# Will this change to a Trainium2 kernel pass its check?

The kernel runs 3 model parts in a row (bertb, ebf, cerebras) on the 8 cores of one Trainium2 chip. It is written with Tile and Bass and kept as a source tree under src/, which a build step joins into one file. The check builds it, runs it in the instruction-level simulator with the race detector on, and compares the outputs with a reference. The source before the change passes.

## The change

~~~diff
--- a/src/bertb/attend_order.py
+++ b/src/bertb/attend_order.py
@@ -1,7 +1,6 @@
 from src.bertb import attend, project
 from src.bertb.attend import CHUNKS, N_KEY
 from src.bertb.config import SEG0, T
-from src.common import tables
 PIECES = [(c, u, piece) for c in range(len(CHUNKS)) for u in range(len(attend.units(c))) for piece in range(3)]
 EARLY = 18
 VALUES = [(c, i) for c in range(3) for i in range(project.CHUNKS[c][1] // 128)]
@@ -26,7 +25,6 @@
     nc.tensor.wait_ge(s.act, n.act)
     nc.tensor.wait_ge(s.dve, n.dve)
     nc.tensor.wait_ge(s.pool, 12)
-    tables.load(k, tables.LOG_EXP)
     nc.scalar.wait_ge(s.pe, n.pe)
     nc.vector.wait_ge(s.pe, n.pe)
     for edge in (slice(SEG0 - 4, SEG0), slice(T, T + 8)):
--- a/src/bertb/load.py
+++ b/src/bertb/load.py
@@ -2,13 +2,13 @@
 from src.bertb.config import D, SEG0, SEGS, WIN
 from src.bertb.plan import B_DOWN, B_O, PE_OUT
 def first(k):
-    load(k, k.nc.sync, 0, ("x0", "wk"))
-    load(k, k.nc.scalar, 1, ("x1", "wk", "wq", "x3", "wv"))
+    load(k, k.nc.sync, 0, ("x1", "wk"))
+    load(k, k.nc.scalar, 1, ("x0", "wk", "wq", "x2", "wv"))
     k.nc.sync.wait_ge(k.s.dve, 1)
     for i, name in enumerate("kqv"):
         b = bass.AP(k.ins[f"bertb_b_{name}"], 0, [[192, 1], [1, 192]])
         k.nc.sync.dma_start(out=k.t["rows0"][0:1, 192 * i : 192 * i + 192], in_=b).then_inc(k.s.first["row"], 16)
-    load(k, k.nc.sync, 0, ("wq", "x2", "x4", "wv"))
+    load(k, k.nc.sync, 0, ("wq", "x3", "x4", "wv"))
 def load(k, engine, half, names):
     tiles = k.ins["bertb_x"][:, :].rearrange("(t p) d -> p t d", p=128)
     for name in names:
--- a/src/bertb/plan.py
+++ b/src/bertb/plan.py
@@ -21,6 +21,7 @@
         ("gm_bm", [120, 2, D], BF16, 70208),
         ("pm", [128, 12], F32, 73280),
         ("nm", [128, 16], BF16, 73344),
+        ("bkq", [128, 3], F32, 73376),
         ("y0a", [128, 384], BF16, 73568),
         ("y0b", [120, D], BF16, 75104),
     ]
@@ -41,7 +42,7 @@
         ("tmp1", [120, D], F32, 29952),
     ]
     return A.table(arena, A.WORK, A.END, first + over_xs + ffn)
-PE_PROJECT, PE_ATTEND, PE_VEC, PE_OUT, PE_NORM, PE_UP, PE_DOWN, PE_END = 1, 17, 20, 23, 25, 29, 53, 58
+PE_PROJECT, PE_ATTEND, PE_VEC, PE_OUT, PE_NORM, PE_UP, PE_DOWN, PE_END = 1, 18, 21, 24, 26, 30, 54, 59
 ATT = {"sc": 48, "mx": 48, "nm": 16, "rw": 16, "rc": 5, "st": 50, "ex": 50, "av": 50, "mv": 5}
 B_KQV, B_O, B_DOWN = 0, 576, 1344
 def units(ins):
--- a/src/bertb/project.py
+++ b/src/bertb/project.py
@@ -1,10 +1,12 @@
 from concourse import bass
 from src.bertb.config import HALF, HEAD, SEG0, T
 from src.bertb.plan import B_KQV, PE_ATTEND
-from src.common.mm import accumulate
-from src.common.types import ACT, ALU
+from src.common import tables
+from src.common.mm import accumulate, warm
+from src.common.tally import Tally
+from src.common.types import ACT, ALU, U32
 CHUNKS = ((0, 512), (512, 512), (1024, 256))
-SELECT = 8
+ON_ACT = (1, 3, 5, 7)
 def frames(k, n):
     nc, s, t = k.nc, k.s, k.t
     nc.gpsimd.wait_ge(s.pool, n.pool)
@@ -17,67 +19,79 @@
     for name in ("ka", "kb"):
         nc.gpsimd.memset(t[name][64:65, :], 1.0).then_inc(s.pool, 1)
     return n._replace(pool=n.pool + 8)
-def select(k, n):
-    nc, s, par = k.nc, k.s, k.t["par"]
-    rows = k.t["rows0"][0:1, B_KQV : B_KQV + 576].rearrange("p (i c) -> p i c", i=3)
-    nc.vector.wait_ge(s.first["row"], 48)
-    nc.vector.wait_ge(s.dve, n.dve)
-    for i, (w, p) in enumerate([(rows, 1)] + [(k.t["wkqv"][:, i], 128) for i in range(3)]):
-        if i:
-            nc.vector.wait_ge(s.first["w" + "kqv"[i - 1]], 32)
-        nc.vector.tensor_scalar(w[:, :, 0:64], w[:, :, 0:64], par[0:p, 1:2], None, ALU.mult).then_inc(s.dve, 1)
-        nc.vector.wait_ge(s.dve, n.dve + 2 * i + 1)
-        nc.vector.scalar_tensor_tensor(w[:, :, 0:64], w[:, :, 128:192], par[0:p, 0:1], w[:, :, 0:64], ALU.mult, ALU.add).then_inc(s.dve, 1)
-def transposes(k, n, lo, hi):
-    nc, s, t = k.nc, k.s, k.t
-    for i in range(lo, hi):
-        bank = i % 4
-        nc.tensor.wait_ge(s.first[f"x{i // 2}"], 16)
-        if i >= 4:
-            nc.tensor.wait_ge(s.act if i % 2 else s.dve, (n.act if i % 2 else n.dve) + evacs(i - 4))
-        for c in range(6):
-            op = nc.tensor.transpose(k.arena.bank16(bank, 128, 128, 128 * c), t["xs"][:, i, 128 * c : 128 * c + 128], t["ident"][:])
-        op.then_inc(s.pe, 1)
-        src = k.arena.bank16(bank, 128, 768).rearrange("p (c q) -> p c q", c=6)
-        dst = t["xT"][:, :, 128 * i : 128 * i + 128]
-        pe = n.pe + i + 2 * (i // 4) + 1
-        if i % 2:
-            nc.scalar.wait_ge(s.pe, pe)
-            nc.scalar.copy(dst, src).then_inc(s.act, 1)
-        else:
-            nc.vector.wait_ge(s.pe, pe)
-            nc.vector.tensor_copy(dst, src).then_inc(s.dve, 1)
-def evacs(i):
-    return i // 2 + 1 + 2 * (i // 4) + (SELECT if i % 2 == 0 and i >= 4 else 0)
-def chunk(k, n, c):
-    nc, s, t = k.nc, k.s, k.t
+def emit(k, n):
+    y = Tally(k, n)
+    tables.load(k, tables.LOG_EXP)
+    k.nc.tensor.wait_ge(k.s.pool, 4)
+    warm(k, 6, 5)
+    tiles = {}
+    for i in range(4):
+        tile(k, y, tiles, i)
+    heads = {"row": select(k, y, k.t["rows0"][0:1, B_KQV : B_KQV + 576].rearrange("p (i c) -> p i c", i=3), ("row", 48))}
+    heads["k"] = select(k, y, k.t["wkqv"][:, 0], ("wk", 32))
+    biases(k, y, heads["row"])
+    heads["q"] = select(k, y, k.t["wkqv"][:, 1], ("wq", 32))
+    chunk(k, y, tiles, 0, 0, heads["k"])
+    chunk(k, y, tiles, 0, 1, heads["q"])
+    for i in range(4, 10):
+        tile(k, y, tiles, i)
+    chunk(k, y, tiles, 1, 0)
+    select(k, y, k.t["wkqv"][:, 2], ("wv", 32))
+    chunk(k, y, tiles, 1, 1)
+    chunk(k, y, tiles, 2, 0)
+    chunk(k, y, tiles, 2, 1)
+    assert y.n.pe == PE_ATTEND
+    return y.n
+def select(k, y, w, arrived):
+    rows, i, _ = w.shape
+    k.nc.vector.wait_ge(k.s.first[arrived[0]], arrived[1])
+    mask = k.t["par"][0:rows, 0:1].bitcast(U32).unsqueeze(1).broadcast_to([rows, i, 64])
+    y.wait(k.nc.vector, ("dve", y.n.dve))
+    return y.up("dve", k.nc.vector.copy_predicated(w[:, :, 0:64], mask, w[:, :, 128:192]))
+def biases(k, y, row):
+    nc, t = k.nc, k.t
+    y.wait(nc.tensor, row)
+    for j in range(2):
+        op = nc.tensor.matmul(
+            k.arena.bank(7, 128, 1, j), t["rows0"][:, B_KQV + 192 * j : B_KQV + 192 * j + 128], t["ones"][:, 0:1], start=True, stop=True
+        )
+    y.wait(nc.vector, y.up("pe", op))
+    y.up("dve", nc.vector.tensor_copy(t["bkq"][:, 0:2], k.arena.bank(7, 128, 2)))
+    y.up("dve", nc.vector.tensor_scalar(t["bkq"][:, 2:3], k.arena.bank(7, 128, 1, 1), 0.125, None, ALU.mult))
+def tile(k, y, tiles, i):
+    nc, t = k.nc, k.t
+    bank = i % 4
+    nc.tensor.wait_ge(k.s.first[f"x{i // 2}"], 16)
+    if i >= 4:
+        y.wait(nc.tensor, tiles[i - 4])
+    for c in range(6):
+        op = nc.tensor.transpose(k.arena.bank16(bank, 128, 128, 128 * c), t["xs"][:, i, 128 * c : 128 * c + 128], t["ident"][:])
+    there = y.up("pe", op)
+    src = k.arena.bank16(bank, 128, 768).rearrange("p (c q) -> p c q", c=6)
+    dst = t["xT"][:, :, 128 * i : 128 * i + 128]
+    if i in ON_ACT:
+        y.wait(nc.scalar, there)
+        tiles[i] = y.up("act", nc.scalar.copy(dst, src))
+    else:
+        y.wait(nc.vector, there)
+        tiles[i] = y.up("dve", nc.vector.tensor_copy(dst, src))
+def chunk(k, y, tiles, c, j, weights=None):
+    nc, t = k.nc, k.t
     lo, size = CHUNKS[c]
-    done = min(4 * c + 4, 10)
-    for j in range(2):
-        g = 2 * c + j
-        if c == 0:
-            nc.tensor.wait_ge(s.dve, n.dve + 2 + 4 + 2 * j)
-        if j == 0:
-            nc.tensor.wait_ge(s.act, n.act + done // 2 + g)
-            nc.tensor.wait_ge(s.dve, n.dve + done // 2 + g + (SELECT if c else 0))
-        ps = k.arena.bank(4 + g % 4, 128, size)
-        accumulate(nc, ps, [(t["wkqv"][:, j, i, 0:128], t["xT"][:, i, lo : lo + size]) for i in range(6)], stop=False)
-        bias = t["rows0"][:, B_KQV + 192 * j : B_KQV + 192 * j + 128]
-        accumulate(nc, ps, [(bias, t["ones"][:, 0:size])], start=False).then_inc(s.pe, 1)
-        nc.vector.wait_ge(s.pe, n.pe + done + g + 1)
-        nc.scalar.wait_ge(s.pe, n.pe + done + g + 1)
-        a, b = (t["ka"], t["kb"]) if j == 0 else (t["qa"], t["qbn"])
-        scale = 0.125 if j else 1.0
-        nc.vector.tensor_scalar(a[0:64, lo : lo + size], ps[0:64], scale, None, ALU.mult).then_inc(s.dve, 1)
-        nc.scalar.activation(out=b[0:64, lo : lo + size], in_=ps[64:128], func=ACT.Copy, scale=scale).then_inc(s.act, 1)
-def emit(k, n):
-    k.nc.tensor.wait_ge(k.s.pool, 4)
-    for c in range(3):
-        transposes(k, n, 4 * c, min(4 * c + 4, 10))
-        if c == 0:
-            select(k, n._replace(dve=n.dve + 2))
-        chunk(k, n, c)
-    return n._replace(pe=n.pe + 16, act=n.act + 11, dve=n.dve + 11 + SELECT)
+    g = 2 * c + j
+    y.wait(nc.tensor, *[tiles[i] for i in range(lo // 128, (lo + size) // 128)], *([weights] if weights else []))
+    if g >= 4:
+        y.wait(nc.tensor, *tiles["out"][g - 4])
+    ps = k.arena.bank(4 + g % 4, 128, size)
+    there = y.up("pe", accumulate(nc, ps, [(t["wkqv"][:, j, i, 0:128], t["xT"][:, i, lo : lo + size]) for i in range(6)]))
+    y.wait(nc.vector, there)
+    y.wait(nc.scalar, there)
+    bias, a, b = t["bkq"], (t["ka"], t["qa"])[j][0:64, lo : lo + size], (t["kb"], t["qbn"])[j][0:64, lo : lo + size]
+    second = (0.125, ALU.mult) if j else (None, ALU.bypass)
+    out = [y.up("dve", nc.vector.tensor_scalar(a, ps[0:64], bias[0:64, j : j + 1], second[0], ALU.add, second[1]))]
+    scale = 0.125 if j else 1.0
+    out.append(y.up("act", nc.scalar.activation(out=b, in_=ps[64:128], func=ACT.Identity, bias=bias[64:128, 2 * j : 2 * j + 1], scale=scale)))
+    tiles.setdefault("out", []).append(out)
 def values(k, n, c, i):
     nc, s, t = k.nc, k.s, k.t
     lo, size = CHUNKS[c]
--- /dev/null
+++ b/src/common/tally.py
@@ -0,0 +1,16 @@
+class Tally:
+    def __init__(self, k, n):
+        self.s, self.n = k.s, n
+    def up(self, name, op):
+        self.n = self.n._replace(**{name: getattr(self.n, name) + 1})
+        op.then_inc(getattr(self.s, name), 1)
+        return name, getattr(self.n, name)
+    def wait(self, engine, *marks):
+        last = {}
+        for name, count in marks:
+            last[name] = max(count, last.get(name, 0))
+        for name, count in last.items():
+            engine.wait_ge(getattr(self.s, name), count)
+    def sem(self, mark):
+        return getattr(self.s, mark[0]), mark[1]
+
~~~

## Review

The change rewrites src/bertb/project.py around a running counter, adds a tile named bkq at 73376, shifts the PE marks and moves an activation table load. What does the file before the change look like, and which waits and increments does it hold?

~~~text
$ cat -n src/bertb/project.py | sed -n '1,80p'
1	from concourse import bass
2	from src.bertb.config import HALF, HEAD, SEG0, T
3	from src.bertb.plan import B_KQV, PE_ATTEND
4	from src.common.mm import accumulate
5	from src.common.types import ACT, ALU
6	CHUNKS = ((0, 512), (512, 512), (1024, 256))
7	SELECT = 8
8	def frames(k, n):
9	    nc, s, t = k.nc, k.s, k.t
10	    nc.gpsimd.wait_ge(s.pool, n.pool)
11	    for name in ("qa", "ka", "kb", "qb"):
12	        nc.gpsimd.memset(t[name][64:128, :], 0.0).then_inc(s.pool, 1)
13	    nc.gpsimd.wait_ge(s.pool, n.pool + 4)
14	    for head in range(2):
15	        nc.gpsimd.memset(t["vab"][:, :, head, HEAD:], 1.0).then_inc(s.pool, 1)
16	    nc.gpsimd.wait_ge(s.pool, n.pool + 6)
17	    for name in ("ka", "kb"):
18	        nc.gpsimd.memset(t[name][64:65, :], 1.0).then_inc(s.pool, 1)
19	    return n._replace(pool=n.pool + 8)
20	def select(k, n):
21	    nc, s, par = k.nc, k.s, k.t["par"]
22	    rows = k.t["rows0"][0:1, B_KQV : B_KQV + 576].rearrange("p (i c) -> p i c", i=3)
23	    nc.vector.wait_ge(s.first["row"], 48)
24	    nc.vector.wait_ge(s.dve, n.dve)
25	    for i, (w, p) in enumerate([(rows, 1)] + [(k.t["wkqv"][:, i], 128) for i in range(3)]):
26	        if i:
27	            nc.vector.wait_ge(s.first["w" + "kqv"[i - 1]], 32)
28	        nc.vector.tensor_scalar(w[:, :, 0:64], w[:, :, 0:64], par[0:p, 1:2], None, ALU.mult).then_inc(s.dve, 1)
29	        nc.vector.wait_ge(s.dve, n.dve + 2 * i + 1)
30	        nc.vector.scalar_tensor_tensor(w[:, :, 0:64], w[:, :, 128:192], par[0:p, 0:1], w[:, :, 0:64], ALU.mult, ALU.add).then_inc(s.dve, 1)
31	def transposes(k, n, lo, hi):
32	    nc, s, t = k.nc, k.s, k.t
33	    for i in range(lo, hi):
34	        bank = i % 4
35	        nc.tensor.wait_ge(s.first[f"x{i // 2}"], 16)
36	        if i >= 4:
37	            nc.tensor.wait_ge(s.act if i % 2 else s.dve, (n.act if i % 2 else n.dve) + evacs(i - 4))
38	        for c in range(6):
39	            op = nc.tensor.transpose(k.arena.bank16(bank, 128, 128, 128 * c), t["xs"][:, i, 128 * c : 128 * c + 128], t["ident"][:])
40	        op.then_inc(s.pe, 1)
41	        src = k.arena.bank16(bank, 128, 768).rearrange("p (c q) -> p c q", c=6)
42	        dst = t["xT"][:, :, 128 * i : 128 * i + 128]
43	        pe = n.pe + i + 2 * (i // 4) + 1
44	        if i % 2:
45	            nc.scalar.wait_ge(s.pe, pe)
46	            nc.scalar.copy(dst, src).then_inc(s.act, 1)
47	        else:
48	            nc.vector.wait_ge(s.pe, pe)
49	            nc.vector.tensor_copy(dst, src).then_inc(s.dve, 1)
50	def evacs(i):
51	    return i // 2 + 1 + 2 * (i // 4) + (SELECT if i % 2 == 0 and i >= 4 else 0)
52	def chunk(k, n, c):
53	    nc, s, t = k.nc, k.s, k.t
54	    lo, size = CHUNKS[c]
55	    done = min(4 * c + 4, 10)
56	    for j in range(2):
57	        g = 2 * c + j
58	        if c == 0:
59	            nc.tensor.wait_ge(s.dve, n.dve + 2 + 4 + 2 * j)
60	        if j == 0:
61	            nc.tensor.wait_ge(s.act, n.act + done // 2 + g)
62	            nc.tensor.wait_ge(s.dve, n.dve + done // 2 + g + (SELECT if c else 0))
63	        ps = k.arena.bank(4 + g % 4, 128, size)
64	        accumulate(nc, ps, [(t["wkqv"][:, j, i, 0:128], t["xT"][:, i, lo : lo + size]) for i in range(6)], stop=False)
65	        bias = t["rows0"][:, B_KQV + 192 * j : B_KQV + 192 * j + 128]
66	        accumulate(nc, ps, [(bias, t["ones"][:, 0:size])], start=False).then_inc(s.pe, 1)
67	        nc.vector.wait_ge(s.pe, n.pe + done + g + 1)
68	        nc.scalar.wait_ge(s.pe, n.pe + done + g + 1)
69	        a, b = (t["ka"], t["kb"]) if j == 0 else (t["qa"], t["qbn"])
70	        scale = 0.125 if j else 1.0
71	        nc.vector.tensor_scalar(a[0:64, lo : lo + size], ps[0:64], scale, None, ALU.mult).then_inc(s.dve, 1)
72	        nc.scalar.activation(out=b[0:64, lo : lo + size], in_=ps[64:128], func=ACT.Copy, scale=scale).then_inc(s.act, 1)
73	def emit(k, n):
74	    k.nc.tensor.wait_ge(k.s.pool, 4)
75	    for c in range(3):
76	        transposes(k, n, 4 * c, min(4 * c + 4, 10))
77	        if c == 0:
78	            select(k, n._replace(dve=n.dve + 2))
79	        chunk(k, n, c)
80	    return n._replace(pe=n.pe + 16, act=n.act + 11, dve=n.dve + 11 + SELECT)
~~~

The old file gave PE mark 17 from the one increment before it, ten transposes and six chunks, and the bias came from rows0 inside the matmul group. In the new code the ScalarE activation of chunk(0,0) reads bkq, written by VectorE, behind a PE wait only. Which definitions and uses of PE_ marks, tables, warm, par and rows0 exist in src?

~~~text
$ grep -rnE 'PE_(PROJECT|ATTEND|END|OUT|VEC)|tables\.|def (warm|accumulate|load)|"par"|rows0|attend_order|project\.|attend\.emit' src
src/ebf/norm_in.py:9:    norm.stats(nc, s, n.dve, n.pool, halves(x), t["stat"], LOC, 16, EPS, t["par"], shift=False)
src/ebf/hand.py:13:    norm.stats(nc, s, n.dve, n.pool, halves(x), t["stat"], m, 0, EPS, t["par"], shift=False)
src/ebf/mlp.py:11:    norm.stats(nc, s, n.dve, n.pool, x, t["stat"], OWN, 0, EPS, t["par"], shift=False)
src/ebf/merge.py:41:        nc.vector.tensor_scalar(t["pairT"][:, :, edge], t["pairT"][:, :, edge], t["par"][:, side : side + 1], None, ALU.mult).then_inc(s.dve, 1)
src/ebf/merge.py:65:    tables.load(k, tables.SILU)
src/ebf/gate.py:52:    nc.gpsimd.tensor_tensor(t["var_g"][:, 1:2], t["var_g"][:, 0:1], t["par"][0:LOC, 4:5], ALU.pow).then_inc(s.pool, 1)
src/ebf/gate.py:75:        nc.vector.tensor_scalar(t["uT"][:, :, edge], t["uT"][:, :, edge], t["par"][:, side : side + 1], None, ALU.mult).then_inc(s.dve, 1)
src/ebf/plan.py:7:PE_NORM = before.PE_END
src/ebf/plan.py:12:PE_ATTEND = PE_SCALE + 1
src/ebf/plan.py:13:PE_PROJECT = PE_ATTEND + 6
src/ebf/plan.py:14:PE_MERGE = PE_PROJECT + 9
src/ebf/plan.py:19:PE_END = PE_HAND + 2
src/ebf/plan.py:70:        return Unit(f"ebf_bias{b}", [LOC, 6, D], parts[0:2], PE_ATTEND + 2 + 4 * b, parts[2])
src/ebf/plan.py:80:        out.append(Unit(f"ebf_out{b}", [128, 6, D], by_chunks(rows("out", D * b, D * b + D), 3), PE_PROJECT + 3))
src/ebf/attend.py:68:    tables.load(k, tables.LOG_EXP)
src/schedule.py:2:from src.bertb import attend_order, ffn, load, mix, norms, output, project
src/schedule.py:62:    n = project.frames(k, n)
src/schedule.py:63:    n = project.emit(k, n)
src/schedule.py:64:    n = project.half_of_b(k, n)
src/schedule.py:65:    n = attend_order.emit(k, n)
src/schedule.py:76:    stream.load(nc, s, [u for u in k.u.values() if 0 < u.after <= ebf_plan.PE_PROJECT])
src/schedule.py:90:    n = ebf_project.keys_values(k, n)
src/schedule.py:91:    ebf_project.send(k, n)
src/schedule.py:93:    n = norms.norm_m0(k, n, bertb_plan.PE_END)
src/schedule.py:96:    n = ebf_project.queries(k, n)
src/schedule.py:102:    n = ebf_attend.emit(k, n)
src/schedule.py:106:    stream.load(k.nc, k.s, [u for u in k.u.values() if u.after > ebf_plan.PE_PROJECT])
src/schedule.py:132:    n = cer_project.emit(k, n)
src/schedule.py:133:    n = cer_attend.emit(k, n)
src/common/mm.py:1:def accumulate(nc, out, pairs, start=True, stop=True, after=None):
src/common/mm.py:7:def warm(k, bank, n):
src/common/stream.py:28:def load(nc, s, units):
src/common/tables.py:4:def load(k, name):
src/common/consts.py:13:            ("par", [128, 8], F32, 3840),
src/common/consts.py:20:def load_id(nc, s, t):
src/common/consts.py:23:    nc.vector.memset(t["rows0"][:], 0.0).then_inc(s.dve, 1)
src/common/consts.py:26:    nc.vector.memset(t["par"][:, 4:5], -0.5).then_inc(s.dve, 1)
src/common/consts.py:34:    par, row, bit = t["par"], t["id_row"], t["bit"]
src/common/sems.py:18:FIRST = ("pid", "wk", "wq", "wv", "x0", "x1", "x2", "x3", "x4", "vec", "row", "rows0", "xpad", "own", "bcast", "bcast0", "pbpad", "row1", "row2", "vec2", "xs2", "ebf_bias0", "ebf_bias1")
src/common/vec.py:18:def load(nc, s, ins, rows):
(82 lines in all)
~~~

The waits of lines 1 to 80 of the old project.py are known. Which tiles lie around byte 73376, where bkq is placed, according to src/bertb/plan.py?

~~~text
$ cat -n src/bertb/plan.py | sed -n '1,75p'
1	from concourse import bass
2	from src.bertb.config import D, HALF, LOC, T, WIDE
3	from src.common import arena as A
4	from src.common.stream import Unit, by_chunks
5	from src.common.types import BF16, F32
6	PAD = T + 8
7	def tensors(arena):
8	    first = [
9	        ("xs", [128, 10, D], BF16, 0),
10	        ("xT", [128, 6, PAD], BF16, 15360),
11	        ("wkqv", [128, 3, 6, 192], BF16, 30816),
12	        ("ka", [128, T], BF16, 42336),
13	        ("kb", [128, T], BF16, 44896),
14	        ("qa", [128, T], BF16, 47456),
15	        ("qbn", [64, PAD], BF16, 50016),
16	        ("qb", [128, 8 * HALF], BF16, 52608),
17	        ("vab", [128, 10, 2, 128], BF16, 54080),
18	        ("recv", [128, 8, WIDE], BF16, 59200),
19	        ("rows0", [128, 2112], BF16, 62272),
20	        ("own", [120, 2, D], BF16, 67136),
21	        ("gm_bm", [120, 2, D], BF16, 70208),
22	        ("pm", [128, 12], F32, 73280),
23	        ("nm", [128, 16], BF16, 73344),
24	        ("y0a", [128, 384], BF16, 73568),
25	        ("y0b", [120, D], BF16, 75104),
26	    ]
27	    over_xs = [
28	        ("pt", [128, 4, 512], BF16, 0),
29	        ("mixa", [64, PAD], BF16, 4096),
30	        ("send", [128, 8, LOC], BF16, 6688),
31	        ("rinv", [64, 512], F32, 9632),
32	        ("kept", [64, 2, 480], F32, 11680),
33	    ]
34	    ffn = [
35	        ("zhat0", [128, 384], BF16, 15392),
36	        ("zhat1", [120, D], BF16, 16896),
37	        ("x1T", [128, 6, WIDE], BF16, 18432),
38	        ("hidT", [128, 24, WIDE], BF16, 20736),
39	        ("tmp0", [128, 384], F32, 15392),
40	        ("gm_bm0", [128, 2, 384], BF16, 33024),
41	        ("tmp1", [120, D], F32, 29952),
42	    ]
43	    return A.table(arena, A.WORK, A.END, first + over_xs + ffn)
44	PE_PROJECT, PE_ATTEND, PE_VEC, PE_OUT, PE_NORM, PE_UP, PE_DOWN, PE_END = 1, 17, 20, 23, 25, 29, 53, 58
45	ATT = {"sc": 48, "mx": 48, "nm": 16, "rw": 16, "rc": 5, "st": 50, "ex": 50, "av": 50, "mv": 5}
46	B_KQV, B_O, B_DOWN = 0, 576, 1344
47	def units(ins):
48	    wo, up, down = ins["bertb_w_o"], ins["bertb_w_up"], ins["bertb_w_down"]
49	    lo, hi = slice(0, 64), slice(64, 128)
50	    out = []
51	    for h in range(2):
52	        a = bass.AP(wo, 128 * h * D, [[D, 64], [192 * D, 4], [1, D]])
53	        b = bass.AP(wo, 64 * D, [[D, 64], [192 * D, 4], [1, D]])
54	        out.append(Unit(f"bertb_wo{h}", [128, 4, D], [(lo, a), (hi, b)], PE_NORM))
55	    for b in range(4):
56	        src = up[:, 768 * b : 768 * b + 768].rearrange("(k p) n -> p k n", p=128)
57	        out.append(Unit(f"bertb_up{b}", [128, 6, 768], by_chunks(src, 3), PE_UP + 6 * b + 6))
58	    for b in range(4):
59	        src = down[768 * b : 768 * b + 768, :].rearrange("(k p) n -> p k n", p=128)
60	        out.append(Unit(f"bertb_down{b}", [128, 6, D], by_chunks(src, 3), PE_DOWN + b + 2))
61	    return out
~~~

In src/bertb/plan.py nm starts at 73344 with 16 BF16 values, 32 bytes, so bkq at 73376 starts right behind it and its 12 bytes end at 73388, before y0a at 73568. Which order of phases and which initial counts does src/schedule.py hand to project.emit?

~~~text
$ cat -n src/schedule.py | sed -n '1,75p'
1	from contextlib import ExitStack
2	from src.bertb import attend_order, ffn, load, mix, norms, output, project
3	from src.bertb import plan as bertb_plan
4	from src.cerebras import attend as cer_attend
5	from src.cerebras import fold
6	from src.cerebras import load as cer_load
7	from src.cerebras import mlp as cer_mlp
8	from src.cerebras import out as cer_out
9	from src.cerebras import output as cer_output
10	from src.cerebras import plan as cer_plan
11	from src.cerebras import project as cer_project
12	from src.common import arena as A
13	from src.common import consts, exchange, sems, stream, vec
14	from src.common.kernel import Kernel
15	from src.common.types import BF16, Counts
16	from src.ebf import attend as ebf_attend
17	from src.ebf import gate, hand, merge, mlp, norm_in, taps
18	from src.ebf import load as ebf_load
19	from src.ebf import output as ebf_output
20	from src.ebf import plan as ebf_plan
21	from src.ebf import project as ebf_project
22	def run(tc, ins, outs):
23	    nc = tc.nc
24	    with ExitStack() as stack:
25	        arena = A.Arena(nc, stack)
26	        t = consts.tensors(arena) | bertb_plan.tensors(arena) | ebf_plan.tensors(arena)
27	        early, late = t | cer_plan.early(arena), cer_plan.tensors(arena)
28	        t = early | late
29	        shapes = {"y0": [1280, 768], "y1": [768, 768], "y1_all": [256, 768], "xpad": [264, 768], "pbpad": [12, ebf_plan.PB]}
30	        dram = {name: nc.dram_tensor(f"{name}_rows", shape, BF16) for name, shape in shapes.items()}
31	        k = Kernel(nc, sems.alloc(tc), t, {}, arena, ins, dram)
32	        d0, d1 = k.s.done
33	        first = [x[:] for x in early.values()] + [arena.psum[:]] + [dram[x][:] for x in ("y1", "y1_all", "xpad", "pbpad")]
34	        with tc.tile_critical(name="bertb_ebf", done={(d0, 1): [dram["y0"][:]], (d0, 2): first}):
35	            first_loads(k)
36	            pid = nc.sync.partition_id()
37	            k.u.update(stream.place(arena, bertb_plan.units(ins) + ebf_plan.units(ins, dram["pbpad"], pid) + cer_plan.units(ins, pid)))
38	            first += [u.tensor[:] for u in k.u.values()]
39	            n = bertb(k, pid)
40	            n = ebf(k, n, pid)
41	        store(nc, tc, pid, [(outs[0][:, :], dram["y0"][:, :])])
42	        last = [x[:] for name, x in late.items() if name != "y2_all0"] + [t[name][:] for name in cer_plan.FROM_BEFORE]
43	        last += [u.tensor[:] for u in k.u.values() if u.name.startswith("cerebras")] + [arena.psum[:], dram["y1_all"][:]]
44	        with tc.tile_critical(name="cerebras", done={(d1, 1): [dram["y1"][:]], (d1, 2): [t["y2_all0"][:]], (d1, 3): last}):
45	            cerebras(k, n, pid)
46	        pairs = [(outs[2][128 * i : 128 * i + 128, :], t[f"y2_all{i}"][:]) for i in range(2)]
47	        store(nc, tc, pid, [(outs[1][:, :], dram["y1"][:, :])] + pairs)
48	def first_loads(k):
49	    consts.load_id(k.nc, k.s, k.t)
50	    load.first(k)
51	def bertb(k, pid):
52	    nc, s, t = k.nc, k.s, k.t
53	    n = consts.emit(nc, s, Counts(), k.arena, t)
54	    early = [u for u in k.u.values() if not u.after]
55	    stream.load(nc, s, early[:6])
56	    load.rows_sync(k)
57	    load.own_sync(k, pid)
58	    stream.load(nc, s, early[6:])
59	    vec.load(nc, s, k.ins, t["vec_rows"])
60	    cer_load.columns(k, pid)
61	    ebf_load.position_bias(k)
62	    n = project.frames(k, n)
63	    n = project.emit(k, n)
64	    n = project.half_of_b(k, n)
65	    n = attend_order.emit(k, n)
66	    n = ffn.pads(k, n)
67	    n = mix.send_segs(k, n)
68	    n = mix.send_rest(k, n)
69	    padded = n.pool
70	    n = ffn.zero_rows(k, n)
71	    load.late_sync(k)
72	    ebf_load.rows(k, n.pool)
73	    ffn.residual(k)
74	    n = vec.transpose(nc, s, n, k.arena, t["vec_rows"], t["ident"], t["vec"], 4)
75	    n = ffn.project(k, n, padded)
~~~

The layout near bkq was settled within the table of bertb. What do src/common/consts.py's lines write into par, rows0, ones and ident, by which engine, and at which counts?

~~~text
$ cat -n src/common/consts.py | sed -n '1,75p'
1	from concourse import bass
2	from src.common import arena as A
3	from src.common.types import ALU, BF16, F32, U32
4	def tensors(arena):
5	    return A.table(
6	        arena, A.CONST, A.DIAG,
7	        [
8	            ("ident", [128, 128], BF16, 0),
9	            ("flip", [128, 128], BF16, 256),
10	            ("ones", [128, 512], BF16, 512),
11	            ("vec", [128, 384], F32, 1536),
12	            ("vec_rows", [128, 3, 128], BF16, 3072),
13	            ("par", [128, 8], F32, 3840),
14	            ("pid", [128, 1], U32, 3872),
15	            ("id_row", [128, 2], BF16, 3904),
16	            ("bit", [128, 1], U32, 3936),
17	            ("stat", [128, 32], F32, 3968),
18	        ],
19	    )
20	def load_id(nc, s, t):
21	    nc.sync.dma_start(out=t["pid"][0:1], in_=bass.AP(nc.partition_id_tensor, 0, [[1, 1], [1, 1]])).then_inc(s.first["pid"], 16)
22	def emit(nc, s, n, arena, t):
23	    nc.vector.memset(t["rows0"][:], 0.0).then_inc(s.dve, 1)
24	    nc.vector.memset(t["vec_rows"][:], 0.0).then_inc(s.dve, 1)
25	    nc.vector.memset(t["ones"][:], 1.0).then_inc(s.dve, 1)
26	    nc.vector.memset(t["par"][:, 4:5], -0.5).then_inc(s.dve, 1)
27	    nc.gpsimd.memset(t["ident"][:], 0.0).then_inc(s.pool, 1)
28	    nc.gpsimd.memset(t["flip"][:], 0.0).then_inc(s.pool, 1)
29	    nc.gpsimd.wait_ge(s.pool, n.pool + 2)
30	    for name, base, step, width in (("ident", 0, -1, 128), ("flip", -119, 1, 128)):
31	        nc.gpsimd.affine_select(
32	            out=t[name][:], in_=t[name][:], compare_op=ALU.not_equal, fill=1.0, base=base, pattern=[[step, width]], channel_multiplier=1
33	        ).then_inc(s.pool, 1)
34	    par, row, bit = t["par"], t["id_row"], t["bit"]
35	    nc.vector.wait_ge(s.first["pid"], 16)
36	    nc.vector.tensor_copy(row[0:1, 0:1], t["pid"][0:1]).then_inc(s.dve, 1)
37	    nc.vector.tensor_scalar(bit[0:1], t["pid"][0:1], 1, None, ALU.bitwise_and).then_inc(s.dve, 1)
38	    nc.vector.wait_ge(s.dve, n.dve + 6)
39	    nc.vector.tensor_copy(row[0:1, 1:2], bit[0:1]).then_inc(s.dve, 1)
40	    nc.tensor.wait_ge(s.dve, n.dve + 7)
41	    index = arena.bank(7, 128, 2)
42	    nc.tensor.matmul(index, t["ones"][0:1, 0:128], row[0:1, :], start=True, stop=True).then_inc(s.pe, 1)
43	    nc.vector.wait_ge(s.pe, n.pe + 1)
44	    nc.vector.tensor_copy(par[:, 0:1], index[:, 1:2]).then_inc(s.dve, 1)
45	    nc.vector.tensor_scalar(par[:, 1:2], index[:, 1:2], -1.0, 1.0, ALU.mult, ALU.add).then_inc(s.dve, 1)
46	    nc.vector.tensor_scalar(par[:, 2:3], index[:, 0:1], 0.5, None, ALU.is_gt).then_inc(s.dve, 1)
47	    nc.vector.tensor_scalar(par[:, 3:4], index[:, 0:1], 6.5, None, ALU.is_lt).then_inc(s.dve, 1)
48	    return n._replace(pe=n.pe + 1, pool=n.pool + 4, dve=n.dve + 11)
~~~

The other tables may place tiles at bytes 73376 to 73388. Which offsets of tiles near 73 thousand, or stream offsets, occur in src?

~~~text
$ grep -rnE ', (7[0-9]{4}|6[5-9][0-9]{3})\)|^(WORK|END|DIAG|CONST)|WORK|A\.END' src
src/ebf/plan.py:23:    diagonals = A.table(arena, A.DIAG, A.WORK, [("dg7", [128, 12, 7, 128], BF16, 0), ("dg3", [128, 12, 3, 128], BF16, 21504)])
src/ebf/plan.py:25:        arena, A.WORK, A.END,
src/ebf/plan.py:40:            ("ones_f", [128, 128], F32, 74592),
src/ebf/plan.py:51:            ("x2", [OWN, D], BF16, 65792),
src/ebf/plan.py:52:            ("xhat2", [OWN, D], BF16, 67328),
src/ebf/plan.py:53:            ("h2T", [128, 6, OWN], BF16, 68864),
src/ebf/plan.py:58:            ("sel", [LOC, 128], BF16, 74336),
src/ebf/plan.py:59:            ("ha_own", [128, 6, 128], BF16, 68672),
src/common/arena.py:5:CONST = BASE + N_SLOT * SLOT
src/common/arena.py:6:CONST_BYTES = 4096
src/common/arena.py:7:DIAG = CONST + CONST_BYTES
src/common/arena.py:8:DIAG_BYTES = 30720
src/common/arena.py:9:WORK = DIAG + DIAG_BYTES
src/common/arena.py:10:END = 229344
src/cerebras/mlp.py:14:END = {"pe": 24, "act": 26, "dve": 22, "pool": 4}
src/cerebras/plan.py:17:        arena, A.WORK, A.END,
src/cerebras/plan.py:26:        arena, A.WORK, A.END,
src/bertb/plan.py:20:        ("own", [120, 2, D], BF16, 67136),
src/bertb/plan.py:21:        ("gm_bm", [120, 2, D], BF16, 70208),
src/bertb/plan.py:22:        ("pm", [128, 12], F32, 73280),
src/bertb/plan.py:23:        ("nm", [128, 16], BF16, 73344),
src/bertb/plan.py:24:        ("y0a", [128, 384], BF16, 73568),
src/bertb/plan.py:25:        ("y0b", [120, D], BF16, 75104),
src/bertb/plan.py:43:    return A.table(arena, A.WORK, A.END, first + over_xs + ffn)
~~~

bkq carries marks 16 and 17 on the dve semaphore: 11 from consts.py line 48, tiles 0 and 2, row, k, then two bias copies. TensorE in chunk(0,0) waits for dve mark 15 and the act marks of tiles 1 and 3. Which library lines name the race detector itself and its ordering rule?

~~~text
$ grep -rnE '[Rr]ace detector|RaceDetector|race_detector|happens-before|vector clock' lib/concourse
(library or docs, not printed)
~~~

The grep showed an ebf table on A.WORK in src/ebf/plan.py. Does any ebf tile that is written during the bertb projection cover bytes 73376 to 73388?

~~~text
$ cat -n src/ebf/plan.py | sed -n '20,66p'
20	B_V, B_MERGE, B_DOWN = 0, 768, 1536
21	PB = 1552
22	def tensors(arena):
23	    diagonals = A.table(arena, A.DIAG, A.WORK, [("dg7", [128, 12, 7, 128], BF16, 0), ("dg3", [128, 12, 3, 128], BF16, 21504)])
24	    return diagonals | A.table(
25	        arena, A.WORK, A.END,
26	        [
27	            ("rows1", [128, 2304], BF16, 0),
28	            ("mixn", [128, D], BF16, 4608),
29	            ("mixT1", [128, 6, LOC], BF16, 6144),
30	            ("aT", [128, 12, LOC], BF16, 9632),
31	            ("uT", [128, 12, LOC], BF16, 12512),
32	            ("cT", [128, 12, LOC], BF16, 15392),
33	            ("sq", [128, 12, LOC], BF16, 18272),
34	            ("mean_g", [128, LOC], F32, 21152),
35	            ("var_g", [LOC, 2], F32, 21632),
36	            ("diag_g", [LOC, LOC], F32, 27840),
37	            ("gated", [128, 12, MID], BF16, 22112),
38	            ("pairT", [128, 12, MID], BF16, 24576),
39	            ("mT", [128, 12, 128], BF16, 15392),
40	            ("ones_f", [128, 128], F32, 74592),
41	            ("prob", [128, 2, D], BF16, 29344),
42	            ("probT", [128, 2, 6, 128], BF16, 32416),
43	            ("key_all", [128, 8, 6, OWN], BF16, 35648),
44	            ("value_all", [128, 6, D], BF16, 44864),
45	            ("xhat", [LOC, D], BF16, 54080),
46	            ("haT", [128, 6, LOC], BF16, 55616),
47	            ("hgT", [128, 6, LOC], BF16, 57056),
48	            ("key_own", [128, 6, OWN], BF16, 58496),
49	            ("value_own", [OWN, D], BF16, 59648),
50	            ("qT", [128, 6, 128], BF16, 61184),
51	            ("x2", [OWN, D], BF16, 65792),
52	            ("xhat2", [OWN, D], BF16, 67328),
53	            ("h2T", [128, 6, OWN], BF16, 68864),
54	            ("hid1T", [128, 12, 128], BF16, 18464),
55	            ("y1", [OWN, D], BF16, 61184),
56	            ("hand_all", [128, 8, 6, 32], BF16, 62720),
57	            ("max_sum", [LOC, 24], F32, 28320),
58	            ("sel", [LOC, 128], BF16, 74336),
59	            ("ha_own", [128, 6, 128], BF16, 68672),
60	            ("xhat3", [32, D], BF16, 54080),
61	            ("hand_own", [128, 6, 32], BF16, 58496),
62	        ],
63	    )
64	def units(ins, pbpad, pid):
65	    w = lambda name, c0, c1: ins[f"ebf_w_{name}"][:, c0:c1].rearrange("(k p) n -> p k n", p=128)
66	    rows = lambda name, r0, r1: ins[f"ebf_w_{name}"][r0:r1, :].rearrange("(k p) n -> p k n", p=128)
~~~

The grep showed cerebras tables on A.WORK at lines 17 and 26 of src/cerebras/plan.py. Does an early cerebras tile cover bytes 73376 to 73388, which bkq now uses?

~~~text
$ cat -n src/cerebras/plan.py | sed -n '1,60p'
1	from concourse import bass
2	from src.common import arena as A
3	from src.common.stream import Unit, by_chunks
4	from src.common.types import BF16, F32
5	from src.cerebras.config import COLS, D, HID, T
6	from src.ebf import plan as before
7	PE_PROJECT = before.PE_END
8	PE_ATTEND = PE_PROJECT + 6
9	PE_OUT = PE_ATTEND + 9
10	PE_NORM = PE_OUT + 2
11	PE_SUM = PE_NORM + 24
12	PE_END = PE_SUM + 2
13	B_V, B_O, B_DOWN = 0, 256, 448
14	FROM_BEFORE = ("ident", "ones", "vec", "par", "stat", "hand_all", "rows2", "bqk2")
15	def early(arena):
16	    return A.table(
17	        arena, A.WORK, A.END,
18	        [
19	            ("rows2", [128, 640], BF16, 9632),
20	            ("ba2", [128, 12], BF16, 35488),
21	            ("bqk2", [128, 4], F32, 35520),
22	        ],
23	    )
24	def tensors(arena):
25	    return A.table(
26	        arena, A.WORK, A.END,
27	        [
28	            ("hx", [128, 6, T], BF16, 0),
29	            ("kc", [128, 2, T], BF16, 10912),
30	            ("qa2", [128, T], BF16, 11936),
31	            ("qb_raw", [128, T], BF16, 12448),
32	            ("qb2", [128, 128], BF16, 12960),
33	            ("vc", [128, 2, T], BF16, 13216),
34	            ("mask", [128, 3, T], BF16, 28448),
35	            ("prob2", [128, 3, T], BF16, 14240),
36	            ("prob2T", [128, 3, 2, 128], BF16, 15776),
37	            ("mix_own", [128, 384], BF16, 17312),
38	            ("xs2", [128, 2, COLS], BF16, 18080),
39	            ("row_own", [128, 2, COLS + 12], BF16, 18848),
40	            ("soft", [128, 8], F32, 19680),
41	            ("mix_all", [128, 8, 384], BF16, 19712),
42	            ("row_all", [128, 8, 2, COLS + 12], BF16, 25856),
43	            ("xhat4", [128, 2, D], BF16, 32416),
44	            ("y2_all0", [128, D], BF16, 32416),
45	            ("y2_all1", [128, D], BF16, 35488),
46	            ("h4T", [128, 12, T], BF16, 38560),
47	            ("hid4T", [128, 6, T], BF16, 44704),
48	            ("part", [128, 2, D], BF16, 47776),
49	            ("sum_all", [128, 8, 2, COLS], BF16, 53920),
50	            ("y2", [128, 2, COLS], BF16, 60064),
51	        ],
52	    )
53	def units(ins, pid):
54	    heads = slice(None)
55	    out = []
56	    for i, name in enumerate("kqv"):
57	        w = ins[f"cerebras_w_{name}"]
58	        a = w[:, bass.ds(pid % 2 * 256, 128)].rearrange("(k p) n -> p k n", p=128)
59	        b = w[:, 128:256].rearrange("(k p) n -> p k n", p=128)
60	        parts = [((heads, heads, slice(0, 128)), a), ((heads, heads, slice(128, 256)), b)]
~~~

In the ebf and cerebras tables no listed tile spans 73376 to 73388. The grep pointed to lib/concourse/race_detector.pyi line 75 and line 112. Does that stub state that ordering follows clocks rather than simulated time?

~~~text
$ cat -n lib/concourse/race_detector.pyi | sed -n '1,80p'
(library or docs, not printed)
~~~

The PE marks of bertb from PE_ATTEND on shift by one. Which waits in src use a literal count on pe, act, dve or pool that would not follow the new counts?

~~~text
$ grep -rnE 'wait_ge\((k\.)?s\.(pe|act|dve|pool), ([0-9]+|[A-Z])|PE_[A-Z]+ *[-+]|(SELECT|evacs)' src
src/ebf/plan.py:8:PE_KEYS = PE_NORM + 2
src/ebf/plan.py:9:PE_GATE = PE_KEYS + 8
src/ebf/plan.py:10:PE_QUERIES = PE_GATE + 26
src/ebf/plan.py:11:PE_SCALE = PE_QUERIES + 6
src/ebf/plan.py:12:PE_ATTEND = PE_SCALE + 1
src/ebf/plan.py:13:PE_PROJECT = PE_ATTEND + 6
src/ebf/plan.py:14:PE_MERGE = PE_PROJECT + 9
src/ebf/plan.py:15:PE_NORM_M = PE_MERGE + 4
src/ebf/plan.py:17:PE_DOWN = PE_UP + 12
src/ebf/plan.py:18:PE_HAND = PE_DOWN + 1
src/ebf/plan.py:19:PE_END = PE_HAND + 2
src/ebf/plan.py:70:        return Unit(f"ebf_bias{b}", [LOC, 6, D], parts[0:2], PE_ATTEND + 2 + 4 * b, parts[2])
src/ebf/plan.py:71:    part = lambda b, done: Unit(f"ebf_in{b}", [128, 6, D], by_chunks(w("in", D * b, D * b + D), 3), PE_GATE + done)
src/ebf/plan.py:73:        Unit("ebf_k", [128, 6, D], by_chunks(w("k", 0, D), 3), PE_KEYS + 7),
src/ebf/plan.py:80:        out.append(Unit(f"ebf_out{b}", [128, 6, D], by_chunks(rows("out", D * b, D * b + D), 3), PE_PROJECT + 3))
src/ebf/plan.py:85:        out.append(Unit(f"ebf_up{b}", [128, 6, D], by_chunks(w("mup", D * b, D * b + D), 3), PE_UP + 6 * b + 6))
src/schedule.py:86:    n = norms.norm_m1(k, n, bertb_plan.PE_DOWN + 1)
src/schedule.py:123:    n = fold.weights(k, n, "v", ebf_plan.PE_HAND + 1)
src/common/vec.py:19:    nc.sync.wait_ge(s.dve, 2)
src/cerebras/plan.py:8:PE_ATTEND = PE_PROJECT + 6
src/cerebras/plan.py:9:PE_OUT = PE_ATTEND + 9
src/cerebras/plan.py:10:PE_NORM = PE_OUT + 2
src/cerebras/plan.py:11:PE_SUM = PE_NORM + 24
src/cerebras/plan.py:12:PE_END = PE_SUM + 2
src/cerebras/plan.py:61:        out.append(Unit(f"cerebras_{name}", [128, 12, 256], parts, PE_PROJECT + 2 * i + 2))
src/bertb/attend_order.py:28:    nc.tensor.wait_ge(s.pool, 12)
src/bertb/project.py:7:SELECT = 8
src/bertb/project.py:37:            nc.tensor.wait_ge(s.act if i % 2 else s.dve, (n.act if i % 2 else n.dve) + evacs(i - 4))
src/bertb/project.py:50:def evacs(i):
src/bertb/project.py:51:    return i // 2 + 1 + 2 * (i // 4) + (SELECT if i % 2 == 0 and i >= 4 else 0)
src/bertb/project.py:62:            nc.tensor.wait_ge(s.dve, n.dve + done // 2 + g + (SELECT if c else 0))
src/bertb/project.py:74:    k.nc.tensor.wait_ge(k.s.pool, 4)
src/bertb/project.py:80:    return n._replace(pe=n.pe + 16, act=n.act + 11, dve=n.dve + 11 + SELECT)
src/bertb/project.py:99:    nc.gpsimd.wait_ge(s.pe, PE_ATTEND)
src/bertb/plan.py:57:        out.append(Unit(f"bertb_up{b}", [128, 6, 768], by_chunks(src, 3), PE_UP + 6 * b + 6))
src/bertb/plan.py:60:        out.append(Unit(f"bertb_down{b}", [128, 6, D], by_chunks(src, 3), PE_DOWN + b + 2))
src/bertb/ffn.py:14:    k.nc.gpsimd.wait_ge(k.s.pe, PE_VEC)
src/bertb/load.py:7:    k.nc.sync.wait_ge(k.s.dve, 1)
src/bertb/load.py:31:    nc.sync.wait_ge(s.pe, PE_OUT)
~~~

The results showed shared counters passed as n and marks built from PE_ names, so the shift to PE_ATTEND 18 follows through; the mask rules of copy_predicated and the Identity entry of the table set were not shown and stay open. A remaining question is whether the check reports the unguarded read of bkq by ScalarE in chunk(0,0).

## Verdict

1. The change replaces the bias matmul, which TensorE ran inside each group behind the select of rows0, by a tile bkq that VectorE copies from bank 7 and that both evacuations read.
2. dve marks: 11 after consts.py line 48, tiles 0 and 2 give 12 and 13, row 14, k 15, bias copies 16 and 17, q select 18.
3. chunk(0,0) makes TensorE wait for dve 15 and the act marks of tiles 1 and 3. ScalarE then waits for that pe mark and reads bkq[64:128, 0:1]. Nothing carries mark 16 to ScalarE; its earlier waits for tiles 1 and 3 are pe marks older than the bias matmul. The copy and the read are unordered. In simulated time the copy likely ends first, during the six matmuls, but the detector keeps clocks (race_detector.pyi), so it likely reports this.
4. VectorE's own read is covered: the q select waits for dve 17. chunk(0,1) waits for 18.
5. Memory: nm ends at 73376, bkq at 73388, y0a starts at 73568; the ebf and cerebras tables hold no tile there.
6. Bank 7: row (14) follows the par reads; its reuse by chunk(1,1) follows tile marks above 17.
7. Counts: 1 + 10 + 6 + 1 = 18 equals PE_ATTEND.
8. Open: Identity in the preloaded set, and the U32 mask on BF16 data. Both weigh less than step 3.

Forecast: data race.

## The check

~~~text
tile_stack_bertb_ebf_cerebras.py: 49 modules, 2191 lines
E   concourse.bass_interp.WorkerRaceCondition: Worker process crashed during simulation: 1 (exit code 1), 2 (exit code 1), 3 (exit code 1), 4 (exit code 1), 5 (exit code 1), 6 (exit code 1), 7 (exit code 1), 8 (exit code 1)
E   Worker 1 raised bass_rust.RaceCondition: Single-core race (core 0)
E   READ(timed_kernel/bkq_119) without proper synchronization with prior op WRITE(timed_kernel/bkq_119) which is DVE instruction #16, but this READ is only synchronized with DVE instructions through #15.
E   Prior Instruction I-411 : DVE TensorCopy wait:S[pe]>=6 out=[dt.float32@timed_kernel/bkq_119_set:[[3, 128], [1, 2]]] in=[dt.float32@psum_set+3584:[[4096, 128], [1, 2]]]  update:S[dve]++1 layer=timed_kernel
E   Current Instruction I-427 : ACT Activation wait:S[pe]>=7 out=[dt.bfloat16@timed_kernel/kb_108_set:[[1280, 64], [1, 512]]] in=[dt.float32@psum_set+264192:[[4096, 64], [1, 512]], dt.float32@timed_kernel/bkq_119_set+192:[[3, 64], [1, 1]], 1, 0] func=ActivationFunctionType.Identity  update:S[act]++1 layer=timed_kernel
E   Prior WRITE AP: PhysicalAccessPattern(ap=[[3, 128], [1, 2]], offset=0, dtype=dt.float32, dynamic_ap_info=None, memref='timed_kernel/bkq_119', memsetref='timed_kernel/bkq_119_set', shape_register=None, bass_ap=None)
E   Current READ AP: PhysicalAccessPattern(ap=[[3, 64], [1, 1]], offset=192, dtype=dt.float32, dynamic_ap_info=None, memref='timed_kernel/bkq_119', memsetref='timed_kernel/bkq_119_set', shape_register=None, bass_ap=None)
E   Shadow view of prior WRITE:110
E   Shadow view of current READ:135
E   Prior Instruction Traceback:
E     File "test_sim_stack_bertb_ebf_cerebras.py", line 1161, in test_tile_stack_bertb_ebf_cerebras
E       _rtest()
E     File "test_sim_stack_bertb_ebf_cerebras.py", line 867, in test_tile_stack_bertb_ebf_cerebras
E       _ret = tile_stack_bertb_ebf_cerebras_kernel(tc, ins, outs)
E     File "src/main.py:15, in tile_stack_bertb_ebf_cerebras_kernel
E       schedule__run(tc, ins, outs)
E     File "src/schedule.py:39, in schedule__run
E       n = schedule__bertb(k, pid)
E     File "src/schedule.py:63, in schedule__bertb
E       n = bertb_project__emit(k, n)
E     File "src/bertb/project.py:32, in bertb_project__emit
E       bertb_project__biases(k, y, heads["row"])
E     File "src/bertb/project.py:59, in bertb_project__biases
E       y.up("dve", nc.vector.tensor_copy(t["bkq"][:, 0:2], k.arena.bank(7, 128, 2)))
E   Current Instruction Traceback:
E     File "test_sim_stack_bertb_ebf_cerebras.py", line 1161, in test_tile_stack_bertb_ebf_cerebras
E       _rtest()
E     File "test_sim_stack_bertb_ebf_cerebras.py", line 867, in test_tile_stack_bertb_ebf_cerebras
E       _ret = tile_stack_bertb_ebf_cerebras_kernel(tc, ins, outs)
E     File "src/main.py:15, in tile_stack_bertb_ebf_cerebras_kernel
E       schedule__run(tc, ins, outs)
E     File "src/schedule.py:39, in schedule__run
E       n = schedule__bertb(k, pid)
E     File "src/schedule.py:63, in schedule__bertb
E       n = bertb_project__emit(k, n)
E     File "src/bertb/project.py:34, in bertb_project__emit
E       bertb_project__chunk(k, y, tiles, 0, 0, heads["k"])
E     File "src/bertb/project.py:93, in bertb_project__chunk
E       out.append(y.up("act", nc.scalar.activation(out=b, in_=ps[64:128], func=common_types__ACT.Identity, bias=bias[64:128, 2 * j : 2 * j + 1], scale=scale)))
E   caused by RuntimeError: in instruction I-427: OpDebugInfo(OpDebugInfoData { op_name: None, tensorizer_id: None, filename: Some("tile_stack_bertb_ebf_cerebras.py"), lineno: Some(458), bass_funcname: Some("bertb_project__chunk"), kernel_name: Some("test_tile_stack_bertb_ebf_cerebras:timed_kernel"), 
E   (The other workers' errors are in this exception's `raised`, and on stderr.)
1 failed
~~~

## Finding the cause

The run reported a race between the bias copy at dve 16 and the chunk(0,0) activation, which is synchronized only through 15. The Identity question and the mask's effect on the outputs are not answered, since the run ended first. Which exact lines in the changed project.py issue the two bias copies, and what follows them on ScalarE?

~~~text
$ cat -n src/bertb/project.py | sed -n '22,96p'
22	def emit(k, n):
23	    y = Tally(k, n)
24	    tables.load(k, tables.LOG_EXP)
25	    k.nc.tensor.wait_ge(k.s.pool, 4)
26	    warm(k, 6, 5)
27	    tiles = {}
28	    for i in range(4):
29	        tile(k, y, tiles, i)
30	    heads = {"row": select(k, y, k.t["rows0"][0:1, B_KQV : B_KQV + 576].rearrange("p (i c) -> p i c", i=3), ("row", 48))}
31	    heads["k"] = select(k, y, k.t["wkqv"][:, 0], ("wk", 32))
32	    biases(k, y, heads["row"])
33	    heads["q"] = select(k, y, k.t["wkqv"][:, 1], ("wq", 32))
34	    chunk(k, y, tiles, 0, 0, heads["k"])
35	    chunk(k, y, tiles, 0, 1, heads["q"])
36	    for i in range(4, 10):
37	        tile(k, y, tiles, i)
38	    chunk(k, y, tiles, 1, 0)
39	    select(k, y, k.t["wkqv"][:, 2], ("wv", 32))
40	    chunk(k, y, tiles, 1, 1)
41	    chunk(k, y, tiles, 2, 0)
42	    chunk(k, y, tiles, 2, 1)
43	    assert y.n.pe == PE_ATTEND
44	    return y.n
45	def select(k, y, w, arrived):
46	    rows, i, _ = w.shape
47	    k.nc.vector.wait_ge(k.s.first[arrived[0]], arrived[1])
48	    mask = k.t["par"][0:rows, 0:1].bitcast(U32).unsqueeze(1).broadcast_to([rows, i, 64])
49	    y.wait(k.nc.vector, ("dve", y.n.dve))
50	    return y.up("dve", k.nc.vector.copy_predicated(w[:, :, 0:64], mask, w[:, :, 128:192]))
51	def biases(k, y, row):
52	    nc, t = k.nc, k.t
53	    y.wait(nc.tensor, row)
54	    for j in range(2):
55	        op = nc.tensor.matmul(
56	            k.arena.bank(7, 128, 1, j), t["rows0"][:, B_KQV + 192 * j : B_KQV + 192 * j + 128], t["ones"][:, 0:1], start=True, stop=True
57	        )
58	    y.wait(nc.vector, y.up("pe", op))
59	    y.up("dve", nc.vector.tensor_copy(t["bkq"][:, 0:2], k.arena.bank(7, 128, 2)))
60	    y.up("dve", nc.vector.tensor_scalar(t["bkq"][:, 2:3], k.arena.bank(7, 128, 1, 1), 0.125, None, ALU.mult))
61	def tile(k, y, tiles, i):
62	    nc, t = k.nc, k.t
63	    bank = i % 4
64	    nc.tensor.wait_ge(k.s.first[f"x{i // 2}"], 16)
65	    if i >= 4:
66	        y.wait(nc.tensor, tiles[i - 4])
67	    for c in range(6):
68	        op = nc.tensor.transpose(k.arena.bank16(bank, 128, 128, 128 * c), t["xs"][:, i, 128 * c : 128 * c + 128], t["ident"][:])
69	    there = y.up("pe", op)
70	    src = k.arena.bank16(bank, 128, 768).rearrange("p (c q) -> p c q", c=6)
71	    dst = t["xT"][:, :, 128 * i : 128 * i + 128]
72	    if i in ON_ACT:
73	        y.wait(nc.scalar, there)
74	        tiles[i] = y.up("act", nc.scalar.copy(dst, src))
75	    else:
76	        y.wait(nc.vector, there)
77	        tiles[i] = y.up("dve", nc.vector.tensor_copy(dst, src))
78	def chunk(k, y, tiles, c, j, weights=None):
79	    nc, t = k.nc, k.t
80	    lo, size = CHUNKS[c]
81	    g = 2 * c + j
82	    y.wait(nc.tensor, *[tiles[i] for i in range(lo // 128, (lo + size) // 128)], *([weights] if weights else []))
83	    if g >= 4:
84	        y.wait(nc.tensor, *tiles["out"][g - 4])
85	    ps = k.arena.bank(4 + g % 4, 128, size)
86	    there = y.up("pe", accumulate(nc, ps, [(t["wkqv"][:, j, i, 0:128], t["xT"][:, i, lo : lo + size]) for i in range(6)]))
87	    y.wait(nc.vector, there)
88	    y.wait(nc.scalar, there)
89	    bias, a, b = t["bkq"], (t["ka"], t["qa"])[j][0:64, lo : lo + size], (t["kb"], t["qbn"])[j][0:64, lo : lo + size]
90	    second = (0.125, ALU.mult) if j else (None, ALU.bypass)
91	    out = [y.up("dve", nc.vector.tensor_scalar(a, ps[0:64], bias[0:64, j : j + 1], second[0], ALU.add, second[1]))]
92	    scale = 0.125 if j else 1.0
93	    out.append(y.up("act", nc.scalar.activation(out=b, in_=ps[64:128], func=ACT.Identity, bias=bias[64:128, 2 * j : 2 * j + 1], scale=scale)))
94	    tiles.setdefault("out", []).append(out)
95	def values(k, n, c, i):
96	    nc, s, t = k.nc, k.s, k.t
~~~

The lines show the two copies at 59 and 60 of src/bertb/project.py; after them ScalarE next gets the wait at line 88 in chunk(0,0), which is for a pe mark. Does a ScalarE wait for the mark of line 60 cure the race, and do the mask and Identity then hold?

The race detector names DVE TensorCopy I-411, the write of bkq at src/bertb/project.py line 59 with dve mark 16, and ACT Activation I-427, the read at line 93 in chunk(0,0), which is synchronized with DVE only through 15. The change moved the biases out of the matmul groups into bkq. Line 82 gives TensorE the marks of tiles 0 to 3 and heads["k"], mark 15, which lies before the copies at lines 59 and 60 (16 and 17). Line 88 gives ScalarE only the resulting pe mark, so no wait carries 16 to it. VectorE itself waits for 17 in the q select at line 49. biases drops its two dve marks and gives ScalarE no wait for them.

~~~diff
--- a/src/bertb/project.py
+++ b/src/bertb/project.py
@@ -57,7 +57,7 @@
         )
     y.wait(nc.vector, y.up("pe", op))
     y.up("dve", nc.vector.tensor_copy(t["bkq"][:, 0:2], k.arena.bank(7, 128, 2)))
-    y.up("dve", nc.vector.tensor_scalar(t["bkq"][:, 2:3], k.arena.bank(7, 128, 1, 1), 0.125, None, ALU.mult))
+    y.wait(nc.scalar, y.up("dve", nc.vector.tensor_scalar(t["bkq"][:, 2:3], k.arena.bank(7, 128, 1, 1), 0.125, None, ALU.mult)))
 def tile(k, y, tiles, i):
     nc, t = k.nc, k.t
     bank = i % 4
~~~

The race on bkq should disappear: ScalarE waits for dve 17 after the copies of tiles 1 and 3 and before the chunk(0,0) activation. TensorE and VectorE reach mark 17 without that activation, so no cycle forms. The check likely passes; the mask's effect on the outputs and Identity are the remaining uncertainty.

~~~text
tile_stack_bertb_ebf_cerebras.py: 49 modules, 2191 lines
Relative error of output 0 in the simulator: 3.541e-03
Relative error of output 1 in the simulator: 5.658e-03
Relative error of output 2 in the simulator: 6.468e-03
1 passed
~~~

## Why

In src/bertb/project.py the change moves the key and query biases into the tile bkq, which VectorE fills at lines 59 and 60, dve marks 16 and 17. In chunk(0,0) TensorE waits for dve 15 at most, and line 88 gives ScalarE the pe mark of that chunk's matmuls, so the activation at line 93 reads bkq with nothing ordering it behind mark 16. The check stopped with a RaceCondition naming that write as DVE instruction #16 and the read as synchronized through #15. With one added edit, a ScalarE wait for mark 17, the check passed.

In these runs, a bias that ScalarE read behind a pe mark alone raced with its VectorE copy, while the bias added inside the matmul group and the copied bias with a ScalarE wait for dve 17 both passed.

Read before the verdict: src/bertb/project.py:1-80, src/bertb/plan.py:1-75, src/schedule.py:1-75, src/common/consts.py:1-75, src/ebf/plan.py:20-66, src/cerebras/plan.py:1-60, lib/concourse/race_detector.pyi:1-80.
